# Will this change to a Trainium2 kernel pass its check?

The kernel runs 3 model parts in a row (eva02, sana, gemma270) on the 8 cores of one Trainium2 chip. It is written with Tile and Bass and kept as a source tree under src/, which a build step joins into one file. The check builds it, runs it in the instruction-level simulator with the race detector on, and compares the outputs with a reference. The source before the change passes.

## The change

~~~diff
--- a/src/sana/attend.py
+++ b/src/sana/attend.py
@@ -31,12 +31,10 @@
     for n in range(3):
         env.rows.open(c.ones, ar.bank(5 + n)[:, 0:CHUNK], "s_b_o", cols(n))
         nc.tensor.matmul(ar.bank(5 + n)[:, 0:CHUNK], c.ident, t["y"][:, cols(n)], start=False, stop=False)
-    spin(nc, s, ar, 4, c.ident, t["hT_s"][:].rearrange("p a b -> p (a b)")[:, 0:512], 8, [])
-def gather_states(env, s, t, free):
+    spin(nc, s, ar, 4, c.ident, t["hT_s"][:].rearrange("p a b -> p (a b)")[:, 0:512], 3, [])
+def gather_states(env, s, t):
     nc, ar, bd = env.nc, env.arena, t["bd"]
     ps = ar.bank(3)[:, 0:297].rearrange("p (j f) -> p j f", f=33)
-    for w in free:
-        s.pe.wait(*w)
     p = s.pe.sig(accumulate(nc, s, ar.bank(3)[:, 0:297], [(env.consts.ident, t["every"][:, r, :]) for r in range(8)]))
     got = []
     for q in range(4):
@@ -46,7 +44,7 @@
         for dst, src in ((bd[r, :, q * 32:q * 32 + 32], ps[r, :, 0:32]), (bd[r, :, 128 + q:129 + q], ps[r, :, 32:33])):
             n = lane.sig(nc.vector.tensor_copy(dst, src) if lane is s.dve else nc.scalar.copy(dst, src))
         got.append((lane, n))
-    spin(nc, s, ar, 4, env.consts.ident, t["hT_s"][:].rearrange("p a b -> p (a b)")[:, 0:512], 8, free)
+    spin(nc, s, ar, 4, env.consts.ident, t["hT_s"][:].rearrange("p a b -> p (a b)")[:, 0:512], 5, [])
     return got
 def mix(env, s, t, q, bd):
     nc, ar = env.nc, env.arena
--- a/src/sana/enter.py
+++ b/src/sana/enter.py
@@ -15,7 +15,7 @@
     norm.chunk(x[:, 0:128])
     norm.chunk(x[:, 512:1024], (s.dve, b))
     norm.finish()
-    spin(nc, s, ar, 7, env.consts.ident, t["hidT"][:, 0, 0:4, :].rearrange("p a b -> p (a b)"), 14, [])
+    spin(nc, s, ar, 7, env.consts.ident, t["hidT"][:, 0, 0:4, :].rearrange("p a b -> p (a b)"), 7, [])
     s.pe.wait(s.dve, b)
     for n in range(3):
         env.rows.open(env.consts.ones, ar.bank(n)[:, 0:CHUNK], "s_b_k", cols(n))
--- a/src/sana/layer.py
+++ b/src/sana/layer.py
@@ -1,19 +1,16 @@
 from src.common.ops import ADD
 from src.eva02 import hidden
 from src.gemma270 import cache, hand
-from src.common.warm import spin
 from src.sana import attend, enter, mlp
 from src.sana.config import CHUNK, cols
 def attention(env, s, t):
     q = attend.query(env, s, t)
     attend.open_residual(env, s, t)
-    free = cache.turn_keys(env, s, t, 2, [3, 4], lanes=(s.act, s.dve))
-    bd = attend.gather_states(env, s, t, free)
+    bd = attend.gather_states(env, s, t)
     env.stream.lift("states", s, s.pe, s.pe.n)
     mx = attend.mix(env, s, t, q, bd)
     norm = mlp.out_projection(env, s, t, mx)
-    free = cache.turn_keys(env, s, t, 3, [0, 1, 2])
-    mlp.second_norm(env, s, t, norm, free)
+    mlp.second_norm(env, s, t, norm)
     s.uses(*(t[n] for n in ("xh_s", "hT_s", "every", "qT", "bd", "mix_s", "mixT", "rden", "y")))
     s.uses(env.consts.half, env.vec_b.cols, env.rows.tile)
 def enter_section(env, t, ex, loads):
@@ -32,9 +29,11 @@
         nc.scalar.preload_act_table_set("gelu_apprx_tanh_and_others")
         up, down, x3 = [], [], mlp.keep_residual(env, s, t)
         own = mlp.up(env, s, t, 0, t["h2T_s"], up, (0, 1, 2), [], False)
-        spin(nc, s, env.arena, 4, env.consts.ident, t["h2T_s"][:, 0:4, :].rearrange("p a b -> p (a b)"), 3, [])
+        keys = x3[1:]
+        for i in (2, 3):
+            keys = cache.turn_keys(env, s, t, i, [6, 7], keys, lanes=(s.dve,))
         par = mlp.up(env, s, t, 1, t["h2T_s_par"], up, (3, 4, 5), [x3[2]], True)
-        done = mlp.down(env, s, t, 1, down, (6, 7, 0), par, False, [own[3]])
+        done = mlp.down(env, s, t, 1, down, (6, 7, 0), par, False, [own[3]] + keys)
         for n in range(3):
             lane = (s.dve, s.act, s.dve)[n]
             lane.wait(s.pe, done[n])
--- a/src/sana/mlp.py
+++ b/src/sana/mlp.py
@@ -17,11 +17,11 @@
     norm.finish()
     spin(nc, s, ar, 0, env.consts.ident, t["mixT"][:].rearrange("p a b -> p (a b)")[:, 0:512], 7, [])
     return norm
-def second_norm(env, s, t, norm, free):
+def second_norm(env, s, t, norm):
     nc, ar, xh, v = env.nc, env.arena, t["xh_s"], env.vec_b
     q = [norm.apply(xh[:, cols(n)], ar.bank(5 + n)[:, 0:CHUNK]) for n in range(3)]
     tiles = [(xh[:, k * 128:k * 128 + 128], q[k // 3], v("s_g_m", k), v("s_b_m", k), t["h2T_s"][:, k, :]) for k in range(9)]
-    got = Turner(nc, s, ar, env.consts.ident, tiles, [3, 4, 0, 1, 2], free, lanes=(s.act, s.dve)).all()
+    got = Turner(nc, s, ar, env.consts.ident, tiles, [3, 4, 0, 1, 2], lanes=(s.act, s.dve)).all()
     s.hold(*q[2], ar.pairs[2], ar.pairs[3])
     for i, bank in enumerate((3, 4, 0, 1, 2)):
         s.hold(*got[min(2 * i + 1, 8)], ar.pairs[bank // 2], t["h2T_s"])
--- a/src/schedule.py
+++ b/src/schedule.py
@@ -20,13 +20,12 @@
     st.add(gemma_loads.keys(g, 1))
     st.add(sana[:5])
     st.fence("stats")
-    st.add(sana[5:9])
+    st.add(sana[5:15])
+    st.fence("states")
+    st.add(sana[15:17])
     st.add(gemma_loads.keys(g, 2))
-    st.add(sana[9:12])
     st.add(gemma_loads.keys(g, 3))
-    st.add(sana[12:15])
-    st.fence("states")
-    st.add(sana[15:])
+    st.add(sana[17:])
     st.add(gemma_loads.weights(g))
 def run(env, outs):
     add_loads(env)
~~~

## Review

The change moves two key turnings from the attention part of src/sana/layer.py into the section after the second norm, and reorders the loads in src/schedule.py. What do the lines of src/sana/layer.py show about the order of work around both places?

~~~text
$ cat -n src/sana/layer.py | sed -n '1,80p'
1	from src.common.ops import ADD
2	from src.eva02 import hidden
3	from src.gemma270 import cache, hand
4	from src.common.warm import spin
5	from src.sana import attend, enter, mlp
6	from src.sana.config import CHUNK, cols
7	def attention(env, s, t):
8	    q = attend.query(env, s, t)
9	    attend.open_residual(env, s, t)
10	    free = cache.turn_keys(env, s, t, 2, [3, 4], lanes=(s.act, s.dve))
11	    bd = attend.gather_states(env, s, t, free)
12	    env.stream.lift("states", s, s.pe, s.pe.n)
13	    mx = attend.mix(env, s, t, q, bd)
14	    norm = mlp.out_projection(env, s, t, mx)
15	    free = cache.turn_keys(env, s, t, 3, [0, 1, 2])
16	    mlp.second_norm(env, s, t, norm, free)
17	    s.uses(*(t[n] for n in ("xh_s", "hT_s", "every", "qT", "bd", "mix_s", "mixT", "rden", "y")))
18	    s.uses(env.consts.half, env.vec_b.cols, env.rows.tile)
19	def enter_section(env, t, ex, loads):
20	    with env.lanes.section("s_enter") as s:
21	        enter.run(env, s, t, hidden.down_own(env, s, t, loads))
22	    ex.gather("states", t["every"][:], t["state"][:], block=True)
23	    env.stream.settle()
24	def attention_section(env, t, ex):
25	    with env.lanes.section("s_attention") as s:
26	        attention(env, s, t)
27	    ex.to_partner("h2_s", t["h2T_s_par"][:], t["h2T_s"][:])
28	    env.stream.settle()
29	def mlp_sections(env, t, ex):
30	    section, nc = env.lanes.section, env.nc
31	    with section("s_up") as s:
32	        nc.scalar.preload_act_table_set("gelu_apprx_tanh_and_others")
33	        up, down, x3 = [], [], mlp.keep_residual(env, s, t)
34	        own = mlp.up(env, s, t, 0, t["h2T_s"], up, (0, 1, 2), [], False)
35	        spin(nc, s, env.arena, 4, env.consts.ident, t["h2T_s"][:, 0:4, :].rearrange("p a b -> p (a b)"), 3, [])
36	        par = mlp.up(env, s, t, 1, t["h2T_s_par"], up, (3, 4, 5), [x3[2]], True)
37	        done = mlp.down(env, s, t, 1, down, (6, 7, 0), par, False, [own[3]])
38	        for n in range(3):
39	            lane = (s.dve, s.act, s.dve)[n]
40	            lane.wait(s.pe, done[n])
41	            src = env.arena.bank((6, 7, 0)[n])[:, 0:CHUNK]
42	            v = lane.sig(nc.scalar.copy(t["part_s"][:, cols(n)], src) if lane is s.act else nc.vector.tensor_copy(t["part_s"][:, cols(n)], src))
43	            s.hold(lane, v, t["part_s"], env.arena.pairs[3], env.arena.pairs[0])
44	        nc.scalar.preload_act_table_set("abs_reciprocal_sqrt_and_small")
45	        s.hold(*own[11], env.arena.pairs[1])
46	        s.hold(*par[11], env.arena.pairs[1], env.arena.pairs[2], t["hidT_s"])
47	        s.uses(t["h2T_s"], t["h2T_s_par"], env.vec_b.cols, env.consts.half)
48	    ex.to_partner("part_s", t["part_s_in"][:], t["part_s"][:])
49	    env.stream.settle()
50	    with section("s_down") as s:
51	        done = mlp.down(env, s, t, 0, down, (2, 3, 4), None, True, [])
52	        for n, _ in down:
53	            env.stream.give(s, n, done[2])
54	        x = s.dve.sig(nc.vector.tensor_tensor(out=t["x3"][:], in0=t["x3"][:], in1=t["part_s_in"][:], op=ADD))
55	        y = []
56	        s.dve.wait(s.dve, x)
57	        for n in range(3):
58	            s.dve.wait(s.pe, done[n])
59	            y.append((s.dve, s.dve.sig(nc.vector.tensor_tensor(out=t["y1"][:, cols(n)], in0=t["x3"][:, cols(n)], in1=env.arena.bank(2 + n)[:, 0:CHUNK], op=ADD))))
60	        s.hold(*y[2], t["y1"])
61	        hand.turn_last_rows(env, s, t, y[0:2], 6, [])
62	        s.uses(t["x3"], t["part_s_in"], t["hidT_s"], env.rows.tile, env.consts.half, *env.arena.pairs[1:4])
63	    ex.swap("tokens", t["x_in"][:], t["hand"][:].rearrange("p s k b -> p s (k b)"), block=True)
64	    env.stream.settle()
~~~

The lines show the old calls of turn_keys at 10 and 15 inside section s_attention, and mlp.up and mlp.down around the new place in s_up. What does turn_keys do with its banks, its waits, its stream entries and its lanes?

~~~text
$ cat -n src/gemma270/cache.py | sed -n '1,80p'
1	from src.gemma270.loads import KEY_TILES
2	def load_values(env, s, t, lane, n):
3	    nc = env.nc
4	    nc.sync.wait_ge(lane.sem, n)
5	    for b in range(2):
6	        src = env.ins["gemma270_v_past"][b, 0].rearrange("(p t) e -> p t e", p=128)
7	        for a in range(0, 17, 6):
8	            tiles = slice(a, min(a + 6, 17))
9	            nc.sync.dma_start(out=t["V"][:, b, tiles], in_=src[:, tiles]).then_inc(env.sem("values"), 16)
10	    s.uses(t["V"])
11	def turn_keys(env, s, t, i, banks, free=(), lanes=None):
12	    nc, ar = env.nc, env.arena
13	    b, t0, t1 = KEY_TILES[i]
14	    load, w = env.stream.take(s)
15	    lanes, read, n = lanes or (s.act,), {}, 0
16	    for j in range(2):
17	        for a in range(t0, t1, 4):
18	            z, bank, lane = min(a + 4, t1), banks[n % len(banks)], lanes[n % len(lanes)]
19	            for x in read.get(bank, free):
20	                s.pe.wait(*x)
21	            for k in range(a, z):
22	                v = nc.tensor.transpose(ar.bank16(bank)[:, (k - a) * 128:(k - a) * 128 + 128], w[:, k - t0, j * 128:j * 128 + 128], env.consts.ident)
23	            p = s.pe.sig(v)
24	            lane.wait(s.pe, p)
25	            dst, src = t["KT"][:, b, j, a * 128:z * 128], ar.bank16(bank)[:, 0:(z - a) * 128]
26	            read[bank] = [(lane, lane.sig(nc.scalar.copy(dst, src) if lane is s.act else nc.vector.tensor_copy(dst, src)))]
27	            n += 1
28	    env.stream.give(s, load, p)
29	    s.uses(t["KT"])
30	    return [x for r in read.values() for x in r]
~~~

What do mlp.keep_residual, mlp.up and mlp.down do with banks 6 and 7, with x3 and with the last argument of mlp.down?

~~~text
$ cat -n src/sana/mlp.py | sed -n '1,80p'
1	from src.common.linear import accumulate
2	from src.common.norm import RowNorm
3	from src.common.ops import ADD, FN
4	from src.common.turn import Turner
5	from src.common.warm import spin
6	from src.sana.config import CHUNK, EPS, HIDDEN_TILES, cols, width
7	def out_projection(env, s, t, mx):
8	    nc, ar = env.nc, env.arena
9	    norm = RowNorm(env, s, "s_m", EPS)
10	    loads = [env.stream.take(s) for _ in range(3)]
11	    for n in range(3):
12	        pairs = [(t["mixT"][:, k, :], loads[k // 3][1][:, k % 3, cols(n)]) for k in range(9)]
13	        p = s.pe.sig(accumulate(nc, s, ar.bank(5 + n)[:, 0:CHUNK], pairs, True, mx))
14	        norm.chunk(ar.bank(5 + n)[:, 0:CHUNK], (s.pe, p))
15	    for n, _ in loads:
16	        env.stream.give(s, n, p)
17	    norm.finish()
18	    spin(nc, s, ar, 0, env.consts.ident, t["mixT"][:].rearrange("p a b -> p (a b)")[:, 0:512], 7, [])
19	    return norm
20	def second_norm(env, s, t, norm, free):
21	    nc, ar, xh, v = env.nc, env.arena, t["xh_s"], env.vec_b
22	    q = [norm.apply(xh[:, cols(n)], ar.bank(5 + n)[:, 0:CHUNK]) for n in range(3)]
23	    tiles = [(xh[:, k * 128:k * 128 + 128], q[k // 3], v("s_g_m", k), v("s_b_m", k), t["h2T_s"][:, k, :]) for k in range(9)]
24	    got = Turner(nc, s, ar, env.consts.ident, tiles, [3, 4, 0, 1, 2], free, lanes=(s.act, s.dve)).all()
25	    s.hold(*q[2], ar.pairs[2], ar.pairs[3])
26	    for i, bank in enumerate((3, 4, 0, 1, 2)):
27	        s.hold(*got[min(2 * i + 1, 8)], ar.pairs[bank // 2], t["h2T_s"])
28	def keep_residual(env, s, t):
29	    out = []
30	    for n in range(3):
31	        out.append((s.act, s.act.sig(env.nc.scalar.copy(t["x3"][:, cols(n)], env.arena.bank(5 + n)[:, 0:CHUNK]))))
32	    s.hold(*out[2], t["x3"])
33	    return out
34	def up(env, s, t, tile, src, loads, banks, free, give):
35	    nc, ar, v, got = env.nc, env.arena, env.vec_b, []
36	    for w in free:
37	        s.pe.wait(*w)
38	    for k in range(9):
39	        if k % 2 == 0 and len(loads) < 5:
40	            loads.append(env.stream.take(s))
41	        w = loads[k // 2][1][:, k % 2]
42	        for m in list(range(8)) + ([11, 8, 9, 10] if k == 8 else [8, 9, 10, 11]):
43	            p = width(m)
44	            ps = ar.bank(banks[m // 4])[0:p, m % 4 * 128:m % 4 * 128 + 128]
45	            x = nc.tensor.matmul(ps, w[:, m * 128:m * 128 + p], src[:, k, :], start=k == 0 and m % 4 == 0, stop=k == 8 and m in (3, 7, 10))
46	        n = s.pe.sig(x)
47	        if give and (k % 2 or k == 8):
48	            env.stream.give(s, loads[k // 2][0], n)
49	    s.act.wait(s.pe, n)
50	    for m in range(HIDDEN_TILES):
51	        p = width(m)
52	        ps = ar.bank(banks[m // 4])[0:p, m % 4 * 128:m % 4 * 128 + 128]
53	        a = s.act.sig(nc.scalar.activation(out=t["hidT_s"][0:p, tile, m, :], in_=ps, func=FN.Gelu_apprx_tanh, bias=v("s_b_mup", m)[0:p], scale=1.0))
54	        got.append((s.act, a))
55	    return got
56	def down(env, s, t, tile, loads, banks, hid, bias, free):
57	    nc, ar, done = env.nc, env.arena, {}
58	    for w in free:
59	        s.pe.wait(*w)
60	    for n in range(3):
61	        if bias:
62	            env.rows.open(env.consts.ones, ar.bank(banks[n])[:, 0:CHUNK], "s_b_mdown", cols(n))
63	    for k in range(HIDDEN_TILES):
64	        if k % 3 == 0 and len(loads) < 4:
65	            loads.append(env.stream.take(s))
66	        if hid:
67	            s.pe.wait(*hid[k])
68	        p = width(k)
69	        for n in range(3):
70	            x = nc.tensor.matmul(ar.bank(banks[n])[:, 0:CHUNK], t["hidT_s"][0:p, tile, k, :], loads[k // 3][1][0:p, k % 3, cols(n)], start=not bias and k == 0, stop=k == 11)
71	            if k == 11:
72	                done[n] = s.pe.sig(x)
73	    return done
~~~

In which order does src/schedule.py add loads and its fences?

~~~text
$ cat -n src/schedule.py | sed -n '1,80p'
1	from src.common import exchange
2	from src.common.outputs import Gathered
3	from src.eva02 import layer as eva02_layer
4	from src.eva02 import loads as eva02_loads
5	from src.eva02 import plan as eva02_plan
6	from src.gemma270 import layer as gemma_layer
7	from src.gemma270 import loads as gemma_loads
8	from src.gemma270 import plan as gemma_plan
9	from src.sana import layer as sana_layer
10	from src.sana import loads as sana_loads
11	from src.sana import plan as sana_plan
12	def add_loads(env):
13	    e, s, g = (lambda n: env.ins["eva02_" + n]), (lambda n: env.ins["sana_" + n]), (lambda n: env.ins["gemma270_" + n])
14	    eva, sana, st = eva02_loads.loads(e), sana_loads.loads(s), env.stream
15	    st.add(eva[:1])
16	    st.fence("start")
17	    st.add(eva[1:10])
18	    st.add(gemma_loads.keys(g, 0))
19	    st.add(eva[10:])
20	    st.add(gemma_loads.keys(g, 1))
21	    st.add(sana[:5])
22	    st.fence("stats")
23	    st.add(sana[5:9])
24	    st.add(gemma_loads.keys(g, 2))
25	    st.add(sana[9:12])
26	    st.add(gemma_loads.keys(g, 3))
27	    st.add(sana[12:15])
28	    st.fence("states")
29	    st.add(sana[15:])
30	    st.add(gemma_loads.weights(g))
31	def run(env, outs):
32	    add_loads(env)
33	    t = env.arena.place_all(eva02_plan.PLAN | sana_plan.PLAN | gemma_plan.plan())
34	    y0, y1 = (Gathered(env, f"y{i}", t[n], w, outs[i]) for i, (n, w) in enumerate((("y", 1024), ("y1", 1152))))
35	    with exchange.opened(env.tc, t, [y0.rows, y1.rows]) as cc:
36	        ex = exchange.Exchange(env.tc, cc)
37	        sana_layer.enter_section(env, t, ex, eva02_layer.run(env, t, ex))
38	        y0.send(ex)
39	        sana_layer.attention_section(env, t, ex)
40	        y0.store(ex)
41	        sana_layer.mlp_sections(env, t, ex)
42	        y1.send(ex)
43	        y1.store(ex)
44	        gemma_layer.attention_section(env, t, ex)
45	        gemma_layer.mlp_sections(env, t, ex, outs[2])
~~~

turn_keys takes the next stream load at line 14, writes KT and gives the load back with PE count p; src/sana/mlp.py takes 3, then 5, then 4 loads. How many entries does the list of src/sana/loads.py hold, in what order and sizes?

~~~text
$ cat -n src/sana/loads.py | sed -n '1,60p'
1	from src.common.stream import Load, by_rows
2	def three(w, u):
3	    return Load((3, 1152), by_rows(w, 3 * u, 3 * u + 3))
4	def loads(g):
5	    out = [three(g(n), u) for n in ("w_k", "w_v", "w_q", "w_o") for u in range(3)]
6	    for k in range(0, 9, 2):
7	        n = min(2, 9 - k)
8	        out.append(Load((n, 1440), by_rows(g("w_mup"), k, k + n)))
9	    out += [three(g("w_mdown"), u) for u in range(3)]
10	    w = g("w_mdown")
11	    out.append(Load((3, 1152), by_rows(w, 9, 11) + [(lambda v: v[0:32, 2], w[1408:1440, :])]))
12	    return out
~~~

The list holds 9 loads of w_k, w_v, w_q, 3 of w_o at 9 to 11, 5 of w_mup at 12 to 16 and 4 of w_mdown from 17. What does pump wait for before it fills a slot?

~~~text
$ cat -n src/common/stream.py | sed -n '1,80p'
1	from src.common.arena import BF16, SLOTS, SLOT
2	class Load:
3	    def __init__(self, shape, parts):
4	        self.shape, self.parts = shape, parts
5	class Stream:
6	    def __init__(self, tc, arena):
7	        self.nc, self.arena = tc.nc, arena
8	        self.filled = [tc.alloc_semaphore(f"filled{i}") for i in range(SLOTS)]
9	        self.level = [0] * SLOTS
10	        self.slots = [arena.place(f"slot{i}", [128, SLOT // 2], BF16, "ring", i * SLOT) for i in range(SLOTS)]
11	        self.fences = {}
12	        self.loads, self.issued, self.taken, self.credit, self.target = [], 0, 0, {}, {}
13	    def add(self, loads):
14	        self.loads += loads
15	    def fence(self, name):
16	        self.fences[name] = len(self.loads)
17	    def lift(self, name, s, lane, count):
18	        del self.fences[name]
19	        self.pump(s, after=(lane, count))
20	    def slot(self, n):
21	        return self.slots[n % SLOTS]
22	    def view(self, n):
23	        shape = self.loads[n].shape
24	        size = 1
25	        for d in shape:
26	            size *= d
27	        flat = self.slot(n)[:, 0:size]
28	        if len(shape) == 1:
29	            return flat
30	        names = " ".join("abc"[:len(shape)])
31	        return flat.rearrange(f"p ({names}) -> p {names}", **dict(zip("abc", shape)))
32	    def pump(self, s, upto=None, after=None):
33	        if after:
34	            self.nc.sync.wait_ge(after[0].sem, after[1])
35	        while self.issued < min([upto or len(self.loads), len(self.loads), *self.fences.values()]):
36	            n = self.issued
37	            if n >= SLOTS:
38	                if n - SLOTS not in self.credit:
39	                    return
40	                lane, count = self.credit[n - SLOTS]
41	                if lane is not None:
42	                    self.nc.sync.wait_ge(lane.sem, count)
43	            view = self.view(n)
44	            for pick, src in self.loads[n].parts:
45	                self.nc.sync.dma_start(out=pick(view), in_=src).then_inc(self.filled[n % SLOTS], 16)
46	                self.level[n % SLOTS] += 16
47	            self.target[n] = self.level[n % SLOTS]
48	            s.hold(s.pe, max(s.pe.n, 1), self.slot(n))
49	            self.issued += 1
50	    def peek(self, n):
51	        return self.view(n)
52	    def landed(self, n):
53	        return self.filled[n % SLOTS], self.target[n]
54	    def take(self, s):
55	        n = self.taken
56	        self.taken += 1
57	        s.pe.wait_dma(self.filled[n % SLOTS], self.target[n])
58	        s.late.append((self.slot(n), lambda: n in self.credit))
59	        return n, self.view(n)
60	    def give(self, s, n, count):
61	        self.credit[n] = (s.pe, count)
62	        s.hold(s.pe, count, self.slot(n))
63	        self.pump(s)
64	    def settle(self):
65	        self.credit = {n: (None, 0) for n in self.credit}
66	def by_rows(src, k0, k1, pick=lambda v: v, cols=None, step=1):
67	    src = src[:, :] if cols is None else src[:, cols]
68	    out = []
69	    for k in range(k0, k1, step):
70	        n = min(step, k1 - k)
71	        part = src[k * 128:(k + n) * 128, :].rearrange("(k p) c -> p k c", k=n)
72	        out.append((lambda v, a=k - k0, b=k - k0 + n: pick(v)[:, a:b], part))
73	    return out
~~~

pump issues a load n >= SLOTS into slot n % SLOTS after the credit of n - SLOTS, and settle drops the waits of those credits. Which loads are taken in src/sana/enter.py, and which pairs of banks are held there?

~~~text
$ cat -n src/sana/enter.py | sed -n '1,80p'
1	from src.common.norm import RowNorm
2	from src.common.ops import FN
3	from src.common.turn import Turner
4	from src.common.warm import spin
5	from src.eva02.hidden import add_partner, residual
6	from src.gemma270 import cache, hand
7	from src.sana.config import CHUNK, EPS, cols
8	def first_norm(env, s, t, last, x2):
9	    nc, ar, x, xh, v = env.nc, env.arena, t["y"], t["xh_s"], env.vec_b
10	    norm = RowNorm(env, s, "s_a", EPS)
11	    a = residual(env, s, t, last, 0, x2)
12	    norm.chunk(x[:, 0:512], (s.dve, a))
13	    b = residual(env, s, t, last, 1, x2)
14	    s.hold(s.dve, b, x)
15	    norm.chunk(x[:, 0:128])
16	    norm.chunk(x[:, 512:1024], (s.dve, b))
17	    norm.finish()
18	    spin(nc, s, ar, 7, env.consts.ident, t["hidT"][:, 0, 0:4, :].rearrange("p a b -> p (a b)"), 14, [])
19	    s.pe.wait(s.dve, b)
20	    for n in range(3):
21	        env.rows.open(env.consts.ones, ar.bank(n)[:, 0:CHUNK], "s_b_k", cols(n))
22	    s.act.wait(s.dve, a)
23	    c = s.act.sig(nc.scalar.copy(x[:, 1024:1152], x[:, 0:128]))
24	    s.hold(s.act, c, x)
25	    before = [(s.act, s.act.n), (s.dve, s.dve.n)]
26	    q = [norm.apply(xh[:, i * 256:i * 256 + 256], x[:, i * 256:i * 256 + 256]) for i in range(4)]
27	    tiles = [(xh[:, k % 8 * 128:k % 8 * 128 + 128], q[k % 8 // 2], v("s_g_a", k), v("s_b_a", k), t["hT_s"][:, k, :]) for k in range(9)]
28	    return Turner(nc, s, ar, env.consts.ident, tiles, [6, 7, 3], before, lanes=(s.act, s.dve)).all()
29	def keys_values(env, s, t, h):
30	    nc, ar, c = env.nc, env.arena, env.consts
31	    done, banks = [], {0: (0, 1, 2), 1: (3, 4, 5)}
32	    for i, key in enumerate(("s_b_k", "s_b_v")):
33	        if i:
34	            s.pe.wait(*h[8])
35	            for n in range(3):
36	                env.rows.open(c.ones, ar.bank(banks[i][n])[:, 0:CHUNK], key, cols(n))
37	        for u in range(3):
38	            load, w = env.stream.take(s)
39	            for k in range(3):
40	                s.pe.wait(*h[u * 3 + k])
41	                for n in range(3):
42	                    v = nc.tensor.matmul(ar.bank(banks[i][n])[:, 0:CHUNK], t["hT_s"][:, u * 3 + k, :], w[:, k, cols(n)], start=False, stop=u * 3 + k == 8)
43	                    if u * 3 + k == 8:
44	                        done.append(s.pe.sig(v))
45	            env.stream.give(s, load, done[-1] if u == 2 else s.pe.sig(v))
46	    got = []
47	    for n in range(3):
48	        s.act.wait(s.pe, done[n])
49	        k_read = s.act.sig(nc.scalar.activation(out=t["kk"][:, cols(n)], in_=ar.bank(banks[0][n])[:, 0:CHUNK], func=FN.Relu))
50	    for n in range(3):
51	        s.dve.wait(s.pe, done[3 + n])
52	        out = t["vv"][:, n * 12:n * 12 + 12, 0:32]
53	        got.append(s.dve.sig(nc.vector.tensor_copy(out, ar.bank(banks[1][n])[:, 0:CHUNK].rearrange("p (a b) -> p a b", b=32))))
54	    s.hold(s.act, k_read - 1, ar.pairs[0])
55	    s.hold(s.act, k_read, ar.pairs[1])
56	    s.hold(s.dve, got[0], ar.pairs[1])
57	    s.hold(s.dve, got[2], ar.pairs[2])
58	    return got
59	def state(env, s, t, v_ready):
60	    nc, ar = env.nc, env.arena
61	    s.pe.wait(s.act, s.act.n)
62	    s.pe.wait(s.pool, s.pool.n)
63	    ps = ar.bank(6)[:, 0:297].rearrange("p (j f) -> p j f", f=33)
64	    for j in range(9):
65	        s.pe.wait(s.dve, v_ready[j // 3])
66	        for q in range(4):
67	            v = nc.tensor.matmul(ps[q * 32:q * 32 + 32, j], t["kk"][:, j * 128 + q * 32:j * 128 + q * 32 + 32], t["vv"][:, 4 * j + q, :], start=True, stop=True)
68	    p = s.pe.sig(v)
69	    s.dve.wait(s.pe, p)
70	    s.hold(s.dve, s.dve.sig(nc.vector.tensor_copy(t["state"][:], ar.bank(6)[:, 0:297])), t["state"], ar.pairs[3])
71	def run(env, s, t, last):
72	    nc = env.nc
73	    x2 = add_partner(env, s, t)
74	    s.pool.wait(s.pe, last[1])
75	    s.pool.sig(nc.gpsimd.memset(t["vv"][:, :, 32:33], 1.0))
76	    s.pool.sig(nc.gpsimd.memset(t["bd"][:], 0.0))
77	    hand.prepare(env, s, t)
78	    cache.turn_keys(env, s, t, 1, [4, 5], lanes=(s.act,))
79	    h = first_norm(env, s, t, last, x2)
80	    s.hold_all(h[-3:], t["hT_s"])
~~~

The change removes the free waits from gather_states in src/sana/attend.py and alters two spins. Which banks do query, open_residual, gather_states and mix use, and which waits guard bank 3 and bank 4?

~~~text
$ cat -n src/sana/attend.py | sed -n '1,80p'
1	from src.common.linear import accumulate
2	from src.common.ops import ADD, FN, MAX, MULT
3	from src.common.turn import Turner
4	from src.common.warm import spin
5	from src.sana.config import CHUNK, DEN_EPS, TILES, cols
6	def query(env, s, t):
7	    nc, ar, v = env.nc, env.arena, env.vec_b
8	    loads = [env.stream.take(s) for _ in range(3)]
9	    got = []
10	    for m in range(9):
11	        ps = ar.bank(m // 4)[:, m % 4 * 128:m % 4 * 128 + 128]
12	        w = accumulate(nc, s, ps, [(loads[k // 3][1][:, k % 3, m * 128:m * 128 + 128], t["hT_s"][:, k, :]) for k in range(TILES)])
13	        if m % 4 < 3 and m < 8:
14	            continue
15	        p = s.pe.sig(w)
16	        lane = (s.act, s.dve)[m // 4 % 2]
17	        lane.wait(s.pe, p)
18	        for i in range(m // 4 * 4, m + 1):
19	            src = ar.bank(m // 4)[:, i % 4 * 128:i % 4 * 128 + 128]
20	            if lane is s.act:
21	                x = nc.scalar.activation(out=t["qT"][:, i, :], in_=src, func=FN.Relu, bias=v("s_b_q", i), scale=1.0)
22	            else:
23	                x = nc.vector.tensor_scalar(out=t["qT"][:, i, :], in0=src, scalar1=v("s_b_q", i), scalar2=0.0, op0=ADD, op1=MAX)
24	            got.append((lane, lane.sig(x)))
25	    for n, _ in loads:
26	        env.stream.give(s, n, p)
27	    return got
28	def open_residual(env, s, t):
29	    nc, ar, c = env.nc, env.arena, env.consts
30	    env.rows.wait(s)
31	    for n in range(3):
32	        env.rows.open(c.ones, ar.bank(5 + n)[:, 0:CHUNK], "s_b_o", cols(n))
33	        nc.tensor.matmul(ar.bank(5 + n)[:, 0:CHUNK], c.ident, t["y"][:, cols(n)], start=False, stop=False)
34	    spin(nc, s, ar, 4, c.ident, t["hT_s"][:].rearrange("p a b -> p (a b)")[:, 0:512], 8, [])
35	def gather_states(env, s, t, free):
36	    nc, ar, bd = env.nc, env.arena, t["bd"]
37	    ps = ar.bank(3)[:, 0:297].rearrange("p (j f) -> p j f", f=33)
38	    for w in free:
39	        s.pe.wait(*w)
40	    p = s.pe.sig(accumulate(nc, s, ar.bank(3)[:, 0:297], [(env.consts.ident, t["every"][:, r, :]) for r in range(8)]))
41	    got = []
42	    for q in range(4):
43	        lane = (s.dve, s.act)[q // 2]
44	        lane.wait(s.pe, p)
45	        r = slice(q * 32, q * 32 + 32)
46	        for dst, src in ((bd[r, :, q * 32:q * 32 + 32], ps[r, :, 0:32]), (bd[r, :, 128 + q:129 + q], ps[r, :, 32:33])):
47	            n = lane.sig(nc.vector.tensor_copy(dst, src) if lane is s.dve else nc.scalar.copy(dst, src))
48	        got.append((lane, n))
49	    spin(nc, s, ar, 4, env.consts.ident, t["hT_s"][:].rearrange("p a b -> p (a b)")[:, 0:512], 8, free)
50	    return got
51	def mix(env, s, t, q, bd):
52	    nc, ar = env.nc, env.arena
53	    for w in bd:
54	        s.pe.wait(*w)
55	    ready = []
56	    for b in range(3):
57	        ps = ar.bank(b)[:, 0:396].rearrange("p (j f) -> p j f", f=132)
58	        for w in (q[3], q[7], q[8])[b:b + 1]:
59	            s.pe.wait(*w)
60	        for j in range(3):
61	            s.pe.wait(*q[3 * b + j])
62	            v = nc.tensor.matmul(ps[:, j], t["qT"][:, 3 * b + j, :], t["bd"][:, 3 * b + j, :], start=True, stop=True)
63	        p = s.pe.sig(v)
64	        s.dve.wait(s.pe, p)
65	        rd = t["rden"][:, b].rearrange("p (j h) -> p j h", h=4)
66	        n = s.dve.sig(nc.vector.tensor_scalar(out=rd, in0=ps[:, :, 128:132], scalar1=DEN_EPS, scalar2=None, op0=ADD))
67	        s.dve.wait(s.dve, n)
68	        n = s.dve.sig(nc.vector.reciprocal(out=rd, in_=rd))
69	        s.dve.wait(s.dve, n)
70	        out = t["mix_s"][:, cols(b)].rearrange("p (j h e) -> p j h e", j=3, h=4)
71	        src = ps[:, :, 0:128].rearrange("p j (h e) -> p j h e", h=4)
72	        ready.append((s.dve, s.dve.sig(nc.vector.tensor_tensor(out=out, in0=src, in1=rd.unsqueeze(3).to_broadcast([128, 3, 4, 32]), op=MULT))))
73	    tiles = [(t["mix_s"][:, k * 128:k * 128 + 128], ready[k // 3], None, None, t["mixT"][:, k, :]) for k in range(9)]
74	    return Turner(nc, s, ar, env.consts.ident, tiles, [3, 4], bd, lanes=(s.act, s.dve)).all()
~~~

The stream class takes SLOTS and SLOT from src/common/arena.py. How many slots are there and where do the regions ring, cache and work lie?

~~~text
$ cat -n src/common/arena.py | sed -n '1,50p'
1	from concourse import mybir
2	F32, BF16 = mybir.dt.float32, mybir.dt.bfloat16
3	SLOT, SLOTS = 7168, 14
4	SIZES = {"consts": 6656, "rows": 5120, "cache": 34816, "land": 19520, "work": 46272, "ring": SLOTS * SLOT}
5	REGIONS, TOTAL = {}, 0
6	for _name, _size in SIZES.items():
7	    REGIONS[_name] = (TOTAL, _size)
8	    TOTAL += _size
9	class Arena:
10	    def __init__(self, nc, ctx):
11	        self.nc, self.base = nc, -(-nc.sbuf_base // 64) * 64
12	        ctx.enter_context(nc.sbuf_tensor("arena", [128, TOTAL + 64], mybir.dt.uint8))
13	        self.pairs = [ctx.enter_context(nc.psum_tensor(f"pair{i}", [128, 1024], F32)) for i in range(4)]
14	    def place(self, name, shape, dtype, region, at):
15	        size = mybir.dt.size(dtype)
16	        for n in shape[1:]:
17	            size *= n
18	        start, length = REGIONS[region]
19	        assert at % 32 == 0 and at + size <= length, (name, region, at, size, length)
20	        return self.nc.alloc_sbuf_tensor_at(name, shape, dtype, offset=self.base + start + at)
21	    def place_all(self, plan):
22	        return {n: self.place(n, *p) for n, p in plan.items()}
23	    def bank(self, i):
24	        return self.pairs[i // 2][:, i % 2 * 512:i % 2 * 512 + 512]
25	    def bank16(self, i):
26	        return self.bank(i).bitcast(BF16)
~~~

There are 14 slots; from load 14 on, a fill needs the credit of n - 14, and waits for its count unless settle has dropped that wait. The Turner in second_norm now gets no free waits. Which waits does the Turner place on PE before the first use of each bank?

~~~text
$ cat -n src/common/turn.py | sed -n '1,40p'
1	from src.common.ops import ADD, FN, MULT
2	class Turner:
3	    def __init__(self, nc, s, arena, ident, tiles, banks, free=(), lanes=None):
4	        self.nc, self.s, self.arena, self.ident, self.tiles, self.banks = nc, s, arena, ident, tiles, banks
5	        self.got, self.readers, self.free, self.lanes = [], {}, free, lanes or (s.dve, s.act)
6	    def pair(self, i):
7	        nc, s, bank = self.nc, self.s, self.banks[i % len(self.banks)]
8	        for w in self.readers.get(bank, self.free):
9	            s.pe.wait(*w)
10	        part = self.tiles[2 * i:2 * i + 2]
11	        for j, (src, ready, *_) in enumerate(part):
12	            s.pe.wait(*ready)
13	            p = src.shape[-1]
14	            v = nc.tensor.transpose(self.arena.bank16(bank)[0:p, j * 128:j * 128 + 128], src, self.ident)
15	        n = s.pe.sig(v)
16	        lane = self.lanes[i % len(self.lanes)]
17	        lane.wait(s.pe, n)
18	        for j, (src, ready, g, b, dst) in enumerate(part):
19	            ps = self.arena.bank16(bank)[0:src.shape[-1], j * 128:j * 128 + 128]
20	            if lane is s.act:
21	                v = nc.scalar.activation(out=dst, in_=ps, func=FN.Identity, scale=g, bias=b) if g is not None else nc.scalar.copy(dst, ps)
22	            elif g is not None:
23	                v = nc.vector.tensor_scalar(out=dst, in0=ps, scalar1=g, scalar2=b, op0=MULT, op1=ADD)
24	            else:
25	                v = nc.vector.tensor_copy(dst, ps)
26	            self.got.append((lane, lane.sig(v)))
27	        self.readers[bank] = [self.got[-1]]
28	    def all(self):
29	        for i in range(-(-len(self.tiles) // 2)):
30	            self.pair(i)
31	        return self.got
~~~

Turner and turn_keys both fall back to free for a bank's first use. The eva02 loads stand ahead of those of sana in the stream. How many does the list hold?

~~~text
$ cat -n src/eva02/loads.py | sed -n '1,40p'
1	from src.common.stream import Load, by_rows
2	from src.eva02.config import CHUNK, chunk
3	def loads(g):
4	    qkv = [part for i, n in enumerate(("w_q", "w_k", "w_v")) for part in by_rows(g(n), 0, 8, lambda v, i=i: v[:, i], step=8)]
5	    out = [Load((3, 8, 128), qkv)]
6	    for a, b in ((0, 3), (3, 6), (6, 8)):
7	        out.append(Load((b - a, 1024), by_rows(g("w_o"), a, b)))
8	    for j in range(3):
9	        out += [Load((8, CHUNK), by_rows(g(n), 0, 8, cols=chunk(j), step=2)) for n in ("w_gate", "w_up")]
10	    for u in range(3):
11	        out.append(Load((3, 1024), by_rows(g("w_down"), 3 * u, 3 * u + 3)))
12	    w = g("w_down")
13	    out.append(Load((2, 1024), [(lambda v: v[:, 0], w[1152:1280, :]), (lambda v: v[0:64, 1], w[1280:1344, :])]))
14	    return out
~~~

Loads 33 and 34 hold the keys, since 14 eva02 loads, 2 keys and 17 sana loads stand ahead. The wait of out_projection on mx decides whether banks 3 and 4 are free for second_norm. How does accumulate use its last argument?

~~~text
$ grep -rnE . src/common/linear.py
1:def accumulate(nc, s, out, pairs, opened=False, ready=()):
2:    pairs = list(pairs)
3:    for k, (lhsT, rhs) in enumerate(pairs):
4:        for w in ready[k:k + 1]:
5:            s.pe.wait(*w)
6:        v = nc.tensor.matmul(out, lhsT, rhs, start=not opened and k == 0, stop=k == len(pairs) - 1)
7:    return v
~~~

src/common/linear.py line 4 waits for each mixT tile. Does the changed kernel pass the check?

## Verdict

1. Change: key parts 2 and 3 are turned in s_up instead of s_attention; their loads follow sana[15:17]; three spins are shorter and the one in s_up is gone.
2. Load order: 14 eva02 loads and 2 keys put sana[0] at 16, so the keys are 33 and 34, between w_mup 28 to 32 and w_mdown 35 to 38, as taken.
3. Heaviest risk, slots: stream.py line 38 needs credit n - 14. Loads 35 to 38 need 21 to 24, the last three given by query (attend.py line 26) before the lift. Loads 33 and 34 need 19 and 20, given in enter.py line 45. All are issued before s_up. No cycle.
4. Banks 6 and 7: x3[1:] guards the first transposes, cache.py line 19 the next, and the returned DVE reads guard mlp.down.
5. Bank 3 in gather_states: the removed waits covered only the moved key copies; pairs held in s_enter order the older reads.
6. second_norm: linear.py line 4 waits for the mixT copies from banks 3 and 4; the mix Turner waits for the DVE reads of banks 0 to 2.
7. KT: uses holds it in s_up. How s_up waits on entry was not read in the library, so that part is likely.

Forecast: passes.

## The check

~~~text
tile_stack_eva02_sana_gemma270.py: 47 modules, 1815 lines
Relative error of output 0 in the simulator: 4.780e-03
Relative error of output 1 in the simulator: 4.270e-03
Relative error of output 2 in the simulator: 5.730e-03
1 passed
~~~

## What the pass rests on

The changed kernel passed, with relative errors of 4.780e-03, 4.270e-03 and 5.730e-03. The moved keys share banks 6 and 7 with mlp.down. Does the list keys in its last argument carry the order between the last DVE reads of the keys and the PE writes there?

The list keys, given to mlp.down behind own[3], makes PE wait for the last DVE copies of key part 3 out of banks 6 and 7 before the down matmuls overwrite those banks. The wait on x3[2] before the second mlp.up covers only ACT copies, and own[3] is an ACT count too. Without keys, no semaphore read in these files orders the last two DVE reads before the PE writes, although the long second mlp.up likely keeps them apart in time. The race detector should report the missing order.

~~~diff
--- a/src/sana/layer.py
+++ b/src/sana/layer.py
@@ -33,7 +33,7 @@
         for i in (2, 3):
             keys = cache.turn_keys(env, s, t, i, [6, 7], keys, lanes=(s.dve,))
         par = mlp.up(env, s, t, 1, t["h2T_s_par"], up, (3, 4, 5), [x3[2]], True)
-        done = mlp.down(env, s, t, 1, down, (6, 7, 0), par, False, [own[3]] + keys)
+        done = mlp.down(env, s, t, 1, down, (6, 7, 0), par, False, [own[3]])
         for n in range(3):
             lane = (s.dve, s.act, s.dve)[n]
             lane.wait(s.pe, done[n])
~~~

Likely a data race: the build should succeed and the simulator should raise RaceCondition on PSUM pair3, between a PE matmul of mlp.down (src/sana/mlp.py line 70) and a DVE tensor_copy of turn_keys (src/gemma270/cache.py line 26).

~~~text
tile_stack_eva02_sana_gemma270.py: 47 modules, 1815 lines
E   concourse.bass_interp.WorkerRaceCondition: Worker process crashed during simulation: 1 (exit code 1), 2 (exit code 1), 3 (exit code 1), 4 (exit code 1), 5 (exit code 1), 6 (exit code 1)
E   Worker 1 raised bass_rust.PsumBankConflict: PSUM bank conflict (core 0): PE WRITE(pair3) and the earlier DVE READ(pair3) both use PSUM bank 6, partitions 0-31, and nothing orders them: the earlier instruction is DVE instruction #179 and engine PE is only synchronized with DVE instructions through #178. Two engines may not access one 2048-byte PSUM bank within the same 32-partition quadrant at the same time, reads included and whether or not their bytes overlap (here partitions 0-127 on DVE and 0-127 on PE): the bank is one single-ported RAM per partition and the hardware does not arbitrate. On trn2 the NEFF runs to completion and NRT reports TRAINIUM_NC_ERROR_TYPE_PSUM_COLLISION (NRT_EXEC_COMPLETED_WITH_ERR, code 1004), a colliding read can return corrupted data and a colliding Activation or DVE write is mostly dropped; measured for every pairing of a PE write, an Activation read or write and a DVE read or write in one block, clean across quadrants and across banks. Order the two with a semaphore wait, or put them on different banks. (neuron-cc's scheduler fences such pairs, in a
E   Prior Instruction I-7205 : DVE TensorCopy wait:S[pe1]>=121 out=[dt.bfloat16@timed_kernel/KT_201_set+7680:[[8704, 128], [1, 512]]] in=[dt.bfloat16@pair3_set:[[2048, 128], [1, 512]]]  update:S[dve1]++1 layer=timed_kernel
E   Current Instruction I-7349 :  PE Matmult wait:S[act1]>=62 out=[dt.float32@pair3_set:[[1024, 128], [1, 384]]] in=[dt.bfloat16@timed_kernel/slot7_101_set:[[3584, 128], [1, 384]], dt.bfloat16@timed_kernel/hidT_s_194_set+1536:[[3072, 128], [1, 128]]] start_tensor_calc=True stop_tensor_calc=False tile_size=(128, 128) tile_position=(0, 0)  layer=timed_kernel
E   Prior READ AP: PhysicalAccessPattern(ap=[[2048, 128], [1, 512]], offset=0, dtype=dt.bfloat16, dynamic_ap_info=None, memref='pair3', memsetref='pair3_set', shape_register=None, bass_ap=None)
E   Current WRITE AP: PhysicalAccessPattern(ap=[[1024, 128], [1, 384]], offset=0, dtype=dt.float32, dynamic_ap_info=None, memref='pair3', memsetref='pair3_set', shape_register=None, bass_ap=None)
E   Prior Instruction Traceback:
E     File "test_sim_stack_eva02_sana_gemma270.py", line 1161, in test_tile_stack_eva02_sana_gemma270
E       _rtest()
E     File "test_sim_stack_eva02_sana_gemma270.py", line 867, in test_tile_stack_eva02_sana_gemma270
E       _ret = tile_stack_eva02_sana_gemma270_kernel(tc, ins, outs)
E     File "src/main.py:17, in tile_stack_eva02_sana_gemma270_kernel
E       schedule__run(common_env__Env(tc, common_arena__Arena(tc.nc, ctx), ins), outs)
E     File "src/schedule.py:40, in schedule__run
E       sana_layer__mlp_sections(env, t, ex)
E     File "src/sana/layer.py:34, in sana_layer__mlp_sections
E       keys = gemma270_cache__turn_keys(env, s, t, i, [6, 7], keys, lanes=(s.dve,))
E     File "src/gemma270/cache.py:26, in gemma270_cache__turn_keys
E       read[bank] = [(lane, lane.sig(nc.scalar.copy(dst, src) if lane is s.act else nc.vector.tensor_copy(dst, src)))]
E   Current Instruction Traceback:
E     File "test_sim_stack_eva02_sana_gemma270.py", line 1161, in test_tile_stack_eva02_sana_gemma270
E       _rtest()
E     File "test_sim_stack_eva02_sana_gemma270.py", line 867, in test_tile_stack_eva02_sana_gemma270
E       _ret = tile_stack_eva02_sana_gemma270_kernel(tc, ins, outs)
E     File "src/main.py:17, in tile_stack_eva02_sana_gemma270_kernel
E       schedule__run(common_env__Env(tc, common_arena__Arena(tc.nc, ctx), ins), outs)
E     File "src/schedule.py:40, in schedule__run
E       sana_layer__mlp_sections(env, t, ex)
E     File "src/sana/layer.py:36, in sana_layer__mlp_sections
E       done = sana_mlp__down(env, s, t, 1, down, (6, 7, 0), par, False, [own[3]])
E     File "src/sana/mlp.py:70, in sana_mlp__down
E       x = nc.tensor.matmul(ar.bank(banks[n])[:, 0:sana_config__CHUNK], t["hidT_s"][0:p, tile, k, :], loads[k // 3][1][0:p, k % 3, sana_config__cols(n)], start=not bias and k == 0, stop=k == 11)
E   (The other workers' errors are in this exception's `raised`, and on stderr.)
1 failed
~~~

## Why

In src/sana/layer.py the moved turn_keys calls transpose key parts 2 and 3 through banks 6 and 7 of pair3, and DVE copies them into KT. The returned list keys, passed to mlp.down, makes PE wait for the last copies before its matmuls overwrite these banks. With keys the check passed. Without it worker 1 raised PsumBankConflict on bank 6: PE was synchronized with DVE only through #178, and the earlier read was #179. The runs do not isolate the load order, the stream's credits or the waits removed from gather_states and second_norm.

In these sources, PE's overwrite of banks 6 and 7 in mlp.down held where its waits reached the last read of them by another engine, and failed where they stopped short of a DVE read.

Read before the verdict: src/sana/layer.py:1-80, src/gemma270/cache.py:1-80, src/sana/mlp.py:1-80, src/schedule.py:1-80, src/sana/loads.py:1-60, src/common/stream.py:1-80, src/sana/enter.py:1-80, src/sana/attend.py:1-80, src/common/arena.py:1-50, src/common/turn.py:1-40, src/eva02/loads.py:1-40.
